# Will this change to a Trainium2 kernel pass its check?

The kernel runs 3 model parts in a row (fnetb, mingru, cerebras) on the 8 cores of one Trainium2 chip. It is written with Tile and Bass and kept as a source tree under src/, which a build step joins into one file. The check builds it, runs it in the instruction-level simulator with the race detector on, and compares the outputs with a reference. The source before the change passes.

## The change

~~~diff
--- a/src/cerebras/mix.py
+++ b/src/cerebras/mix.py
@@ -3,10 +3,10 @@
 from src.cerebras.spread import SLOTS, weight_left
 from src.common.env import ACT, ALU, P
 from src.common.turns import turn_blocks
-def weighted_sum(env, head, bank):
-    values, spread = env.get("values", "spread_p")
+def weighted_sum(env, head):
+    values, spread = env.get("values"), env.get("spread_p")[head]
     quads = SLOTS[head] // 4
-    ps = env.arena.bank("mix", bank, [P])
+    ps = env.arena.bank("mix", head, [P])
     for q in range(quads):
         for j in range(4):
             for group in range(4):
@@ -14,18 +14,16 @@
                 env.nc.tensor.matmul(ps[group * 32 : (group + 1) * 32, :], weight_left(spread, head, group, q, j),
                                      values[quad // QUADS][:, quad % QUADS, j, :], start=q == 0 and j == 0,
                                      stop=q == quads - 1 and j == 3)
-    return ps
+    env.live.setdefault("sums", {})[head] = ps
 def mix(env):
     nc, take = env.nc, env.arena.take
-    v, new, inverse = env.get("v", "new_weights", "inverse")
+    v, new, inverse, sums = env.get("v", "new_weights", "inverse", "sums")
     out, turned, every = take("cerebras.mix"), take("cerebras.mix_turned"), take("cerebras.all_mix")
     parity = env.consts.parity(nc.vector)
     with env.exchange.open(every[:]) as port:
         for head in range(2):
-            ps = weighted_sum(env, head, 2 + head)
-            nc.vector.scalar_tensor_tensor(v[:, head, :], v[:, head, :], new[head][:], ps[:], ALU.mult, ALU.add)
-            nc.scalar.activation(out[:, head, :], v[:, head, :], ACT.Copy, scale=inverse[head][:])
-        for head in range(2):
+            nc.vector.scalar_tensor_tensor(v[:, head, :], v[:, head, :], new[head][:], sums[head][:], ALU.mult, ALU.add)
+            nc.vector.tensor_scalar(out[:, head, :], v[:, head, :], inverse[head][:], None, ALU.mult)
             t = turn_blocks(env, 6 + head, [out[:, head, :]])
             if head == 0:
                 nc.vector.tensor_copy(turned[:, bass.ds(parity * 64, P)], t[:, 0, :])
--- a/src/cerebras/norms.py
+++ b/src/cerebras/norms.py
@@ -23,7 +23,7 @@
     x = env.get("all_x2")[:].rearrange("p r n -> p (r n)")
     normed, h = take("cerebras.normed_m"), take("cerebras.h_m")
     cols = [slice(i * 384, (i + 1) * 384) for i in range(4)]
-    moments, rstd = mean_and_rstd(env, [x[:, c] for c in cols], EPS)
+    moments, rstd = mean_and_rstd(env, [x[:, c] for c in cols], EPS, mark="x2")
     center(env, [normed[:, c] for c in cols], [x[:, c] for c in cols], moments, rstd)
     turn_out(env, normed[:], [h[:, m, :] for m in range(BLOCKS)], 0, "cerebras_g_m", "cerebras_b_m")
     env.put(cerebras_h_m=h)
--- a/src/cerebras/out_proj.py
+++ b/src/cerebras/out_proj.py
@@ -12,7 +12,7 @@
         accumulate(env, ps[:], [(heads[:, h * P : (h + 1) * P], w_o[:, h, :]) for h in range(HEADS)])
         add_rows(env, ps[:], env.consts.row("cerebras_b_o"))
         own = x[:, bass.ds((env.consts.number(nc.vector) % 4) * COLS, COLS)]
-        nc.vector.tensor_tensor(short[:], ps[:], own, ALU.add)
+        env.marks.set("mix", nc.vector.tensor_tensor(short[:], ps[:], own, ALU.add))
         port.all_gather(short[:])
         nc.vector.tensor_tensor(x2[:], ps[:], own, ALU.add)
         nc.gpsimd.tensor_tensor(x2[:], x2[:], env.get("bias_down")[:], ALU.add)
--- a/src/cerebras/plan.py
+++ b/src/cerebras/plan.py
@@ -13,7 +13,8 @@
     "w_up": ("wa", 18432, [4, CORE_HIDDEN], BF16, BLOCKS // 4),
     "w_down": ("wa", 0, [2, WIDTH], BF16, HIDDEN_BLOCKS // 2),
     "spread_q": ("wb", 0, [6144], BF16),
-    "spread_p": ("wb", 12288, [6144], BF16),
+    "spread_p0": ("wb", 12288, [4096], BF16),
+    "spread_p1": ("wb", 20480, [2048], BF16),
     "w_o": ("wb", 24576, [BLOCKS, COLS], BF16),
     "head_bias": ("const", 6144, [2, 2], F32),
     "head_rows": ("const", 6176, [2, 128], BF16),
@@ -24,7 +25,7 @@
     "v": ("act", 4096, [2, 128], F32),
     "scratch": ("act", 5120, [128], F32),
     "h": ("act", 6144, [2, BLOCKS, 128], BF16),
-    "weights": ("act", 12288, [2, 4, 4, 32], BF16),
+    "weights": ("act", 12288, [4, 4, 32], BF16, 2),
     "mix": ("act", 14336, [2, 128], BF16),
     "mix_turned": ("act", 14848, [COLS], BF16),
     "all_mix": ("act", 15360, [8, COLS], BF16),
--- a/src/cerebras/scores.py
+++ b/src/cerebras/scores.py
@@ -1,26 +1,23 @@
 from src.cerebras.spread import SLOTS, left, spread_query_view
 from src.common.env import ALU, P
 def clear_spread(env):
-    spread_q, spread_p = env.arena.take("cerebras.spread_q"), env.arena.take("cerebras.spread_p")
-    env.nc.vector.memset(spread_q[:], 0.0)
-    env.nc.vector.memset(spread_p[:], 0.0)
+    spread_q, spread_p = env.arena.take("cerebras.spread_q"), [env.arena.take(f"cerebras.spread_p{i}") for i in range(2)]
+    for tile in (spread_q, *spread_p):
+        env.nc.vector.memset(tile[:], 0.0)
     env.put(spread_q=spread_q, spread_p=spread_p)
 def spread_query(env):
     q, spread = env.get("q", "spread_q")
     for head in range(2):
         own = q[:, head, :].rearrange("p (g c) -> p g c", g=4)[:, :, : SLOTS[head]]
         env.nc.vector.tensor_copy(spread_query_view(spread, head), own)
-def scores(env):
+def scores(env, head):
     keys, spread = env.get("keys", "spread_q")
-    out = []
-    for head in range(2):
-        ps = env.arena.bank("scores", 2 + head, [P])
-        for slot in range(SLOTS[head]):
-            for group in range(4):
-                env.nc.tensor.matmul(ps[group * 32 : (group + 1) * 32, :], left(spread, head, group, slot),
-                                     keys[head][:, group * SLOTS[head] + slot, :], start=slot == 0, stop=slot == SLOTS[head] - 1)
-        out.append(ps)
-    env.put(scores=out)
+    ps = env.arena.bank("scores", 2 + head, [P])
+    for slot in range(SLOTS[head]):
+        for group in range(4):
+            env.nc.tensor.matmul(ps[group * 32 : (group + 1) * 32, :], left(spread, head, group, slot),
+                                 keys[head][:, group * SLOTS[head] + slot, :], start=slot == 0, stop=slot == SLOTS[head] - 1)
+    env.live.setdefault("scores", {})[head] = ps
 def new_scores(env):
     nc = env.nc
     q, k = env.get("q", "k")
@@ -29,7 +26,7 @@
     for head in range(2):
         ps = env.arena.bank("new", 6 + head, [P])
         nc.tensor.matmul(ps[:], q[:, head, :], k[:, head, :], start=True, stop=True)
-        score = env.arena.small("new_score", [1])
+        score = env.arena.small(f"new_score_{head}", [1])
         nc.vector.scalar_tensor_tensor(scratch[:], ps[:], 1.0, env.consts.ident32[:], ALU.mult, ALU.mult, accum_out=score[:])
         out.append(score)
     env.put(new_scores=out)
--- a/src/cerebras/softmax.py
+++ b/src/cerebras/softmax.py
@@ -1,32 +1,30 @@
 from src.cerebras.spread import SLOTS, spread_weight_view
 from src.common.env import ACT, ALU, BF16, P
-def softmax(env):
-    nc, small = env.nc, env.arena.small
-    scores, new = env.get("scores", "new_scores")
-    weights = env.arena.take("cerebras.weights")
-    new_weights, inverse = [], []
-    for head in range(2):
-        peak, fresh, total = small("peak", [1]), small("fresh", [1]), small("total", [1])
-        nc.vector.reduce_max(peak[:], scores[head][:], axis=env.axis_x)
-        nc.vector.tensor_scalar(peak[:], peak[:], new[head][:], -1.0, ALU.max, ALU.mult)
-        fourfold = scores[head][:].rearrange("p (i j) -> p j i", j=4).unsqueeze(2).broadcast_to([P, 4, 4, 32])
-        nc.scalar.activation(weights[:, head], fourfold, ACT.Exp, bias=peak[:], accum_out=total[:])
-        nc.scalar.activation(fresh[:], new[head][:], ACT.Exp, bias=peak[:])
-        nc.vector.scalar_tensor_tensor(total[:], total[:], 0.25, fresh[:], ALU.mult, ALU.add)
-        nc.vector.reciprocal(total[:], total[:])
-        new_weights.append(fresh)
-        inverse.append(total)
-    env.put(weights=weights, new_weights=new_weights, inverse=inverse)
-def spread_weights(env):
+def softmax(env, head):
     nc = env.nc
-    weights, spread = env.get("weights", "spread_p")
-    for head in range(2):
-        turned = env.arena.bank("weights", 4 + head, [4, P], BF16)
-        for j in range(4):
-            nc.tensor.transpose(turned[:, j, :], weights[:, head, j].rearrange("p d i -> p (d i)"), env.consts.ident[:])
-        n = SLOTS[head]
-        for s in range(4):
-            own = turned[s * 32 : (s + 1) * 32].rearrange("p j (g c) -> p g c j", g=4)[:, :, s:n:4, :]
-            out = spread_weight_view(spread, head, s)
-            nc.vector.tensor_copy(out, own) if s % 2 else nc.scalar.activation(out, own, ACT.Copy)
+    small = lambda name: env.arena.small(f"{name}_{head}", [1])
+    scores, new = env.get("scores")[head], env.get("new_scores")[head]
+    if head == 0:
+        env.put(weights=[env.arena.take("cerebras.weights", i) for i in range(2)], new_weights={}, inverse={})
+    weights = env.get("weights")[head]
+    peak, fresh, total = small("peak"), small("fresh"), small("total")
+    nc.vector.reduce_max(peak[:], scores[:], axis=env.axis_x)
+    nc.vector.tensor_scalar(peak[:], peak[:], new[:], -1.0, ALU.max, ALU.mult)
+    fourfold = scores[:].rearrange("p (i j) -> p j i", j=4).unsqueeze(2).broadcast_to([P, 4, 4, 32])
+    nc.scalar.activation(weights[:], fourfold, ACT.Exp, bias=peak[:], accum_out=total[:])
+    nc.scalar.activation(fresh[:], new[:], ACT.Exp, bias=peak[:])
+    nc.vector.scalar_tensor_tensor(total[:], total[:], 0.25, fresh[:], ALU.mult, ALU.add)
+    nc.vector.reciprocal(total[:], total[:])
+    env.get("new_weights")[head] = fresh
+    env.get("inverse")[head] = total
+def spread_weights(env, head):
+    nc = env.nc
+    weights, spread = env.get("weights")[head], env.get("spread_p")[head]
+    turned = env.arena.bank("weights", 4 + head, [4, P], BF16)
+    for j in range(4):
+        nc.tensor.transpose(turned[:, j, :], weights[:, j].rearrange("p d i -> p (d i)"), env.consts.ident[:])
+    for s in range(4):
+        own = turned[s * 32 : (s + 1) * 32].rearrange("p j (g c) -> p g c j", g=4)[:, :, s : SLOTS[head] : 4, :]
+        out = spread_weight_view(spread, head, s)
+        nc.scalar.activation(out, own, ACT.Copy) if head else nc.vector.tensor_copy(out, own)
 
--- a/src/cerebras/spread.py
+++ b/src/cerebras/spread.py
@@ -10,10 +10,10 @@
     return tile[:, at : at + 32]
 def spread_weight_view(tile, head, s):
     quads = SLOTS[head] // 4
-    first = tile[s * 32 : (s + 1) * 32, START[head] + s : START[head] + s + 1]
+    first = tile[s * 32 : (s + 1) * 32, s : s + 1]
     partitions = list(first.ap)[0]
     return bass.AP(first.tensor, first.offset, [list(partitions), [quads * 128, 4], [132, quads], [32, 4]])
 def weight_left(tile, head, group, quad, j):
-    at = START[head] + ((group * (SLOTS[head] // 4) + quad) * 4 + j) * 32
+    at = ((group * (SLOTS[head] // 4) + quad) * 4 + j) * 32
     return tile[:, at : at + 32]
 
--- a/src/common/consts.py
+++ b/src/common/consts.py
@@ -2,14 +2,15 @@
 from concourse import bass
 from concourse.masks import make_identity
 from src.common.env import BF16, CORES, F32, P
-from src.common.vectors import COLUMNS, EARLY_ROWS, ROWS, count, load_vectors
+from src.common.vectors import COLUMNS, EARLY_ROWS, FIRST_COLUMNS, ROWS, count, load_vectors
 BEFORE, NOT_BEFORE, ODD, EVEN = 0, 3, 6, 7
 PLAN = {
     "ident": ("const", 0, [P], BF16),
     "ident32": ("const", 256, [P], F32),
     "ones": ("const", 768, [P], BF16),
     "place_row": ("const", 1024, [9], F32),
-    "columns": ("const", 1088, [count(COLUMNS)], F32),
+    "columns_a": ("const", 1088, [count(COLUMNS[:FIRST_COLUMNS])], F32),
+    "columns_b": ("const", 1152, [count(COLUMNS[FIRST_COLUMNS:])], F32),
     "rows": ("const", 1536, [sum(n for _, n in ROWS)], BF16),
     "minus_half": ("const", 7520, [1], F32),
     "place_short": ("const", 7552, [9], BF16),
@@ -40,9 +41,9 @@
         self.load_place()
         self.vectors = load_vectors(env, nc.scalar)
     def column(self, name, block=0, n=1):
-        first, size = self.vectors.where[name]
+        columns, first, size = self.vectors.where[name]
         assert block + n <= size
-        return self.vectors.columns[:, first + block : first + block + n]
+        return columns[:, first + block : first + block + n]
     def row(self, name, first=0, n=None):
         rows, start, size = self.vectors.where[name]
         n = size - first if n is None else n
--- /dev/null
+++ b/src/common/tables.py
@@ -0,0 +1,4 @@
+def load_table(env, function):
+    spot = env.arena.small("table", [1])
+    env.nc.scalar.activation(spot[:], env.consts.ident32[:, 0:1], function)
+
--- a/src/common/turns.py
+++ b/src/common/turns.py
@@ -9,17 +9,15 @@
 def turn_out(env, row, outs, bank, gain, bias=None):
     nc, column = env.nc, env.consts.column
     blocks = len(outs)
-    half = (blocks + 1) // 2
-    for start in (0, half):
-        part = range(start, min(start + half, blocks))
-        turned = turn_blocks(env, bank + start // half, [row[:, every(blocks, m)] for m in part])
-        for m in part:
-            scale, shift = column(gain, m), column(bias, m) if bias else None
-            source = turned[:, m - start, :]
-            if m % 2:
-                nc.scalar.activation(outs[m], source, ACT.Identity, bias=shift if bias else 0.0, scale=scale)
-            elif bias:
-                nc.vector.tensor_scalar(outs[m], source, scale, shift, ALU.mult, ALU.add)
-            else:
-                nc.vector.tensor_scalar(outs[m], source, scale, None, ALU.mult)
+    turned = [env.arena.bank("turn", bank + i, [(blocks + 1) // 2, P], BF16) for i in range(2)]
+    for m, out in enumerate(outs):
+        source = turned[m % 2][:, m // 2, :]
+        nc.tensor.transpose(source, row[:, every(blocks, m)], env.consts.ident[:])
+        scale, shift = column(gain, m), column(bias, m) if bias else None
+        if m % 2:
+            nc.scalar.activation(out, source, ACT.Identity, bias=shift if bias else 0.0, scale=scale)
+        elif bias:
+            nc.vector.tensor_scalar(out, source, scale, shift, ALU.mult, ALU.add)
+        else:
+            nc.vector.tensor_scalar(out, source, scale, None, ALU.mult)
 
--- a/src/common/vectors.py
+++ b/src/common/vectors.py
@@ -1,5 +1,5 @@
 from types import SimpleNamespace
-from src.common.env import BF16, P
+from src.common.env import ACT, BF16, P
 from src.common.products import every
 COLUMNS = (
     ("fnetb_g_a0", 6), ("fnetb_b_a0", 6), ("fnetb_b_m0up", 12),
@@ -12,6 +12,7 @@
 )
 HEADS = ("cerebras_b_q", "cerebras_b_k")
 EARLY_ROWS = (("fnetb_g_b0", 768), ("fnetb_b_b0", 768))
+FIRST_COLUMNS = 2
 def count(columns):
     return sum(n for _, n in columns)
 def load_vectors(env, engine):
@@ -31,19 +32,20 @@
     with env.tc.tile_critical(done={(sem, 16 * len(loads)): [tile[:] for tile in (*tiles, heads)]}):
         for out, in_ in loads:
             engine.dma_start(out=out, in_=in_).then_inc(sem, 16)
-    return SimpleNamespace(where=where, heads=heads, columns=None)
-def spread_columns(env, bank):
+    return SimpleNamespace(where=where, heads=heads)
+def spread_columns(env, bank, first, last):
     nc, v = env.nc, env.consts.vectors
-    ps = env.arena.bank("columns", bank, [count(COLUMNS)])
+    total = count(COLUMNS[first:last])
+    ps = env.arena.bank("columns", bank, [total])
+    tile = env.arena.take("const.columns_a" if first == 0 else "const.columns_b")
     at = 0
-    for name, n in COLUMNS:
-        row, start, size = v.where[name]
-        v.where[name] = (at, n)
+    for name, n in COLUMNS[first:last]:
+        row, begin, size = v.where[name]
         for k in range(n):
-            nc.tensor.matmul(ps[:, at + k : at + k + 1], row[:, start:][:, every(n, k, 0, size)], env.consts.ones[:, :1], start=True, stop=True)
+            nc.tensor.matmul(ps[:, at + k : at + k + 1], row[:, begin:][:, every(n, k, 0, size)], env.consts.ones[:, :1], start=True, stop=True)
+        v.where[name] = (tile, at, n)
         at += n
-    v.columns = env.arena.take("const.columns")
-    nc.vector.tensor_copy(v.columns[:], ps[:])
+    nc.vector.tensor_copy(tile[:], ps[:])
 def turn_heads(env, bank):
     turned = env.arena.bank("heads", bank, [2, 3], dtype=BF16)
     env.nc.tensor.transpose(turned[:].rearrange("p v h -> p (v h)"), env.consts.vectors.heads[:], env.consts.ident[:6, :6])
@@ -55,5 +57,5 @@
     for first in range(0, n, step):
         ps = env.arena.bank("spread_row", bank, [step])
         nc.tensor.matmul(ps[:], env.consts.ones[:], env.consts.row(name, first, step), start=True, stop=True)
-        nc.vector.tensor_copy(out[:, first : first + step], ps[:])
+        nc.scalar.activation(out[:, first : first + step], ps[:], ACT.Copy)
 
--- a/src/fnetb/block.py
+++ b/src/fnetb/block.py
@@ -9,7 +9,9 @@
     for i, (f, slots) in enumerate(own_first(HIDDEN_BLOCKS, OWN_FIRST)):
         ps = env.arena.bank("up", i % 4, [slots.stop - slots.start, P])
         accumulate(env, ps[:], [(w_up[k][:, every(HIDDEN_BLOCKS, f)], x1[:, slots, k * P : (k + 1) * P]) for k in range(BLOCKS)])
-        nc.scalar.activation(hidden[:, f, slots, :], ps[:], ACT.Gelu_apprx_tanh, bias=c.column("fnetb_b_m0up", f))
+        done = nc.scalar.activation(hidden[:, f, slots, :], ps[:], ACT.Gelu_apprx_tanh, bias=c.column("fnetb_b_m0up", f))
+        if i == OWN_FIRST:
+            env.marks.set("x1", done)
     env.put(hidden=hidden)
 def down(env):
     x1, hidden, w_down = env.get("x1", "hidden", "fnetb_w_down")
--- a/src/mingru/block.py
+++ b/src/mingru/block.py
@@ -13,7 +13,9 @@
             accumulate(env, ps[-1][:], [(w[k][:, every(HIDDEN_BLOCKS, f)], h[:, slots, k * P : (k + 1) * P]) for k in range(BLOCKS)])
         out = hidden[:, f, slots, :]
         nc.scalar.activation(out, ps[0][:], ACT.Silu)
-        nc.vector.tensor_tensor(out, ps[1][:], out, ALU.mult)
+        gated = nc.vector.tensor_tensor(out, ps[1][:], out, ALU.mult)
+        if i == OWN_FIRST:
+            env.marks.set("h_m", gated)
     env.put(hidden=hidden)
 def down(env):
     x1, hidden, w_down = env.get("mingru_x1", "hidden", "mingru_w_down")
--- a/src/mingru/recurrence.py
+++ b/src/mingru/recurrence.py
@@ -27,7 +27,9 @@
             nc.scalar.activation(k, gate[:, 0, :], ACT.Tanh, bias=bias[:, c : c + 1], scale=0.5)
             nc.gpsimd.tensor_scalar(f, k, -0.5, 0.5, ALU.mult, ALU.add)
             nc.gpsimd.tensor_scalar(k, k, 0.5, 0.5, ALU.mult, ALU.add)
-            nc.vector.scalar_tensor_tensor(f, update[:, 0, :], consts.column("mingru_b_u", c), f, ALU.add, ALU.mult)
+            gated = nc.vector.scalar_tensor_tensor(f, update[:, 0, :], consts.column("mingru_b_u", c), f, ALU.add, ALU.mult)
+            if (slot, c) == (OTHER, 0):
+                env.marks.set("h", gated)
             if before:
                 scans(*before)
             before = (c, slot)
--- a/src/schedule.py
+++ b/src/schedule.py
@@ -3,13 +3,15 @@
 from src.cerebras import norms as cerebras_norms
 from src.cerebras.cache import load_keys, load_values, turn_keys
 from src.cerebras.hand_over import hand_over
-from src.cerebras.mix import mix
+from src.cerebras.mix import mix, weighted_sum
 from src.cerebras.out_proj import out_proj as cerebras_out
 from src.cerebras.qkv import key, query, value
 from src.cerebras.scores import clear_spread, new_scores, scores, spread_query
 from src.cerebras.softmax import softmax, spread_weights
+from src.common.env import ACT
 from src.common.outputs import store_columns, store_tokens
-from src.common.vectors import spread_columns
+from src.common.tables import load_table
+from src.common.vectors import COLUMNS, FIRST_COLUMNS, spread_columns
 from src.fnetb import block as fnetb_block
 from src.fnetb import loads as fnetb_loads
 from src.fnetb.norm_a import norm_a
@@ -29,74 +31,89 @@
     return lambda env: load_values(env, range(first, last))
 def hold(mark):
     return lambda env: env.stream.hold(mark)
+def table(function):
+    return lambda env: load_table(env, function)
 STAGES = (
     ("f.load", fnetb_loads.load_transform),
     ("short", lambda env: env.stream.shorten()),
     ("f.load", fnetb_loads.load_up),
+    ("f.turn", turn_time),
+    ("f.mix_time", mix_time),
+    ("f.columns", lambda env: spread_columns(env, 7, 0, FIRST_COLUMNS)),
+    ("f.mix_width", mix_width),
+    ("f.rows", fnetb_loads.spread_rows),
+    ("f.norm_a", norm_a),
+    ("f.columns", lambda env: spread_columns(env, 7, FIRST_COLUMNS, len(COLUMNS))),
+    ("table", table(ACT.Gelu_apprx_tanh)),
+    ("f.up", fnetb_block.up),
+    ("hold", hold("x1")),
     ("f.load", fnetb_loads.load_down),
     ("m.load", mingru_loads.load_gates),
-    ("f.turn", turn_time),
-    ("f.mix_time", mix_time),
-    ("f.mix_width", mix_width),
-    ("f.columns", lambda env: spread_columns(env, 7)),
-    ("c.load", keys_in(0, 4)),
-    ("m.load", mingru_loads.load_side_and_out),
-    ("c.load", keys_in(4, 7)),
-    ("f.norm_a", norm_a),
-    ("f.rows", fnetb_loads.spread_rows),
+    ("f.down", fnetb_block.down),
     ("c.bias", cerebras_loads.pick_biases),
     ("m.place", lambda env: env.consts.spread_place(7)),
-    ("f.up", fnetb_block.up),
-    ("f.down", fnetb_block.down),
-    ("c.keys", keys_turned(0, "aaaaaa")),
     ("f.norm_b", norm_b),
-    ("m.load", mingru_loads.load_gate_up),
-    ("m.load", mingru_loads.load_down),
+    ("hold", hold("f.sums")),
+    ("m.load", mingru_loads.load_side_and_out),
+    ("c.load", keys_in(0, 2)),
+    ("table", table(ACT.Silu)),
     ("m.norm_a", mingru_norms.norm_a),
     ("m.scans", local_scans),
+    ("hold", hold("h")),
+    ("c.load", keys_in(2, 7)),
+    ("m.load", mingru_loads.load_gate_up),
     ("m.share_ends", share_ends),
     ("m.side", side_branch),
     ("m.weigh", weigh_scans),
-    ("c.keys", keys_turned(6, "aaaa")),
+    ("c.keys", keys_turned(0, "aaaaaa")),
     ("m.start", start_states),
-    ("hold", hold("ends")),
-    ("c.load", keys_in(7, 8)),
-    ("c.load", cerebras_loads.load_q),
     ("m.finish", finish_scans),
     ("m.out", out_proj),
     ("hold", hold("m.sums")),
+    ("m.load", mingru_loads.load_down),
+    ("c.keys", keys_turned(6, "aaaaa")),
+    ("m.norm_m", mingru_norms.norm_m),
+    ("m.gate_up", mingru_block.gate_up),
+    ("hold", hold("h_m")),
+    ("c.load", keys_in(7, 10)),
+    ("c.load", cerebras_loads.load_q),
     ("c.load", cerebras_loads.load_kv),
-    ("c.keys", keys_turned(10, "aaaaa")),
-    ("m.norm_m", mingru_norms.norm_m),
-    ("c.load", keys_in(8, 12)),
-    ("c.load", values_in(0, 3)),
-    ("f.store", lambda env: store_tokens(env, 0, env.get("y0")[:])),
-    ("m.gate_up", mingru_block.gate_up),
     ("c.clear", clear_spread),
     ("m.down", mingru_block.down),
     ("c.clear", cerebras_norms.clear_slots),
     ("c.hand_over", hand_over),
-    ("c.keys", keys_turned(15, "adadadada")),
+    ("c.keys", keys_turned(11, "adadad")),
+    ("hold", hold("y1")),
+    ("c.load", keys_in(10, 12)),
+    ("c.keys", keys_turned(17, "adadada")),
     ("c.norm_a", cerebras_norms.norm_a),
     ("hold", hold("x")),
-    ("c.load", values_in(3, 9)),
+    ("c.load", values_in(0, 12)),
     ("c.load", cerebras_loads.load_out),
-    ("c.load", values_in(9, 12)),
-    ("c.load", cerebras_loads.load_up),
     ("c.bias", cerebras_loads.spread_bias_down),
     ("c.query", query),
     ("c.query", spread_query),
-    ("c.scores", scores),
     ("c.key", key),
     ("c.new", new_scores),
+    ("table", table(ACT.Exp)),
+    ("c.scores", lambda env: scores(env, 0)),
+    ("c.scores", lambda env: scores(env, 1)),
+    ("c.softmax", lambda env: softmax(env, 0)),
     ("c.value", value),
+    ("c.softmax", lambda env: softmax(env, 1)),
+    ("c.weights", lambda env: spread_weights(env, 0)),
+    ("c.weights", lambda env: spread_weights(env, 1)),
+    ("table", table(ACT.Gelu_apprx_tanh)),
+    ("c.mix", lambda env: weighted_sum(env, 0)),
+    ("c.mix", lambda env: weighted_sum(env, 1)),
+    ("c.mix", mix),
+    ("f.store", lambda env: store_tokens(env, 0, env.get("y0")[:])),
+    ("c.out", cerebras_out),
+    ("hold", hold("mix")),
+    ("c.load", cerebras_loads.load_up),
     ("c.load", cerebras_loads.load_down),
-    ("c.softmax", softmax),
-    ("c.weights", spread_weights),
-    ("c.mix", mix),
-    ("c.out", cerebras_out),
+    ("c.norm_m", cerebras_norms.norm_m),
     ("m.store", lambda env: store_tokens(env, 1, env.get("y1")[:])),
-    ("c.norm_m", cerebras_norms.norm_m),
     ("c.up", cerebras_block.up),
     ("c.down", cerebras_block.down),
     ("c.store", lambda env: store_columns(env, 2, env.get("y2")[:], env.arena.take("cerebras.box"))),
~~~

## Review

The change moves loads, holds, banks and tiles around. Which files does src/ contain, so that the arena can be located?

~~~text
$ wc -l src/*
    1 src/NAME
  206 src/build.py
   26 src/cerebras/block.py
   51 src/cerebras/cache.py
   30 src/cerebras/config.py
    5 src/cerebras/hand_over.py
   37 src/cerebras/loads.py
   36 src/cerebras/mix.py
   29 src/cerebras/norms.py
   19 src/cerebras/out_proj.py
   42 src/cerebras/plan.py
   29 src/cerebras/qkv.py
   35 src/cerebras/scores.py
   31 src/cerebras/softmax.py
   18 src/cerebras/spread.py
   41 src/common/arena.py
   71 src/common/consts.py
   24 src/common/env.py
   65 src/common/exchange.py
   31 src/common/halves.py
   35 src/common/norms.py
   11 src/common/ordering.py
   14 src/common/outputs.py
   14 src/common/products.py
   37 src/common/stream.py
   24 src/common/turns.py
   58 src/common/vectors.py
   23 src/fnetb/block.py
   17 src/fnetb/config.py
   22 src/fnetb/loads.py
   14 src/fnetb/norm_a.py
   13 src/fnetb/norm_b.py
   21 src/fnetb/plan.py
   36 src/fnetb/transform.py
   24 src/main.py
   26 src/mingru/block.py
   45 src/mingru/chain.py
   22 src/mingru/config.py
   11 src/mingru/loads.py
   15 src/mingru/norms.py
   14 src/mingru/out_proj.py
   33 src/mingru/plan.py
   56 src/mingru/recurrence.py
  108 src/schedule.py
 1520 total
~~~

The listing shows src/common/arena.py at 41 lines. How does the arena place tiles and banks, and what do its take, bank and small functions do with a name that is taken twice?

~~~text
$ cat -n src/common/arena.py | sed -n '1,41p'
1	from math import prod
2	from concourse import bass
3	from src.common.env import BF16, F32, P
4	ZONES = {
5	    "const": (0, 8192),
6	    "key": (8192, 49152),
7	    "val": (57344, 49152),
8	    "wa": (106496, 36864),
9	    "wb": (143360, 36864),
10	    "act": (180224, 30720),
11	}
12	BANK_BYTES = 2048
13	BANKS = 8
14	SIZE = {BF16: 2, F32: 4}
15	class Arena:
16	    def __init__(self, tc, stack, plans):
17	        self.sbuf = stack.enter_context(tc.tile_pool(name="arena", bufs=1))
18	        self.psum = stack.enter_context(tc.tile_pool(name="banks", bufs=1, space=bass.MemoryType.PSUM))
19	        self.small_pool = stack.enter_context(tc.tile_pool(name="small", bufs=2))
20	        self.plan = {f"{layer}.{name}": spec for layer, plan in plans.items() for name, spec in plan.items()}
21	        for name, (zone, at, shape, dtype, *copies) in self.plan.items():
22	            need = prod(shape) * SIZE[dtype] * (copies[0] if copies else 1)
23	            assert at % 32 == 0 and at + need <= ZONES[zone][1], f"{name} does not fit in zone {zone}: {at} + {need}"
24	        self.serial = 0
25	    def label(self, name):
26	        self.serial += 1
27	        return f"{name.replace('.', '_')}_{self.serial}"
28	    def take(self, name, copy=0, parts=P):
29	        zone, at, shape, dtype, *copies = self.plan[name]
30	        assert copy < (copies[0] if copies else 1)
31	        offset = ZONES[zone][0] + at + copy * prod(shape) * SIZE[dtype]
32	        label = self.label(name)
33	        return self.sbuf.tile([parts, *shape], dtype, name=label, tag=label, offset=offset)
34	    def take_all(self, name):
35	        return [self.take(name, i) for i in range(self.plan[name][4])]
36	    def bank(self, name, bank, shape=(512,), dtype=F32, parts=P):
37	        assert prod(shape) * SIZE[dtype] <= (BANKS - bank) * BANK_BYTES
38	        label = self.label(f"ps_{name}")
39	        return self.psum.tile([parts, *shape], dtype, name=label, tag=label, offset=bank * BANK_BYTES)
40	    def small(self, tag, shape, dtype=F32, parts=P):
41	        return self.small_pool.tile([parts, *shape], dtype, name=tag, tag=tag)
~~~

The arena gives fixed offsets under a fresh label at each take, while small uses one tag per name with two buffers. How many columns do COLUMNS hold, so that columns_b at byte 1152 of zone const stays below the rows at 1536?

~~~text
$ cat -n src/common/vectors.py | sed -n '1,58p'
1	from types import SimpleNamespace
2	from src.common.env import BF16, P
3	from src.common.products import every
4	COLUMNS = (
5	    ("fnetb_g_a0", 6), ("fnetb_b_a0", 6), ("fnetb_b_m0up", 12),
6	    ("mingru_g_a", 6), ("mingru_b_u", 6), ("mingru_b_f", 6), ("mingru_g_m", 6),
7	    ("cerebras_g_a", 12), ("cerebras_b_a", 12),
8	    ("cerebras_g_m", 12), ("cerebras_b_m", 12), ("cerebras_b_up", 6),
9	)
10	ROWS = (
11	    ("fnetb_b_m0down", 768), ("mingru_b_o", 768), ("cerebras_b_o", 192), ("cerebras_b_v", 384), ("cerebras_b_down", 192),
12	)
13	HEADS = ("cerebras_b_q", "cerebras_b_k")
14	EARLY_ROWS = (("fnetb_g_b0", 768), ("fnetb_b_b0", 768))
15	def count(columns):
16	    return sum(n for _, n in columns)
17	def load_vectors(env, engine):
18	    ins, take = env.ins, env.arena.take
19	    where, loads, tiles = {}, [], []
20	    for tile, names in (("const.column_rows", [(name, n * P) for name, n in COLUMNS]), ("const.rows", ROWS), ("const.early_rows", EARLY_ROWS)):
21	        tile = take(tile, parts=1)
22	        tiles.append(tile)
23	        at = 0
24	        for name, n in names:
25	            loads.append((tile[:, at : at + n], ins[name].rearrange("(o n) -> o n", o=1)))
26	            where[name] = (tile, at, n)
27	            at += n
28	    heads = take("const.heads", parts=6)
29	    loads += [(heads[3 * i : 3 * i + 3, :], ins[name].rearrange("(h e) -> h e", e=P)) for i, name in enumerate(HEADS)]
30	    sem = env.tc.alloc_semaphore("vectors")
31	    with env.tc.tile_critical(done={(sem, 16 * len(loads)): [tile[:] for tile in (*tiles, heads)]}):
32	        for out, in_ in loads:
33	            engine.dma_start(out=out, in_=in_).then_inc(sem, 16)
34	    return SimpleNamespace(where=where, heads=heads, columns=None)
35	def spread_columns(env, bank):
36	    nc, v = env.nc, env.consts.vectors
37	    ps = env.arena.bank("columns", bank, [count(COLUMNS)])
38	    at = 0
39	    for name, n in COLUMNS:
40	        row, start, size = v.where[name]
41	        v.where[name] = (at, n)
42	        for k in range(n):
43	            nc.tensor.matmul(ps[:, at + k : at + k + 1], row[:, start:][:, every(n, k, 0, size)], env.consts.ones[:, :1], start=True, stop=True)
44	        at += n
45	    v.columns = env.arena.take("const.columns")
46	    nc.vector.tensor_copy(v.columns[:], ps[:])
47	def turn_heads(env, bank):
48	    turned = env.arena.bank("heads", bank, [2, 3], dtype=BF16)
49	    env.nc.tensor.transpose(turned[:].rearrange("p v h -> p (v h)"), env.consts.vectors.heads[:], env.consts.ident[:6, :6])
50	    return turned
51	def spread_row(env, name, out, bank):
52	    nc = env.nc
53	    n = out.shape[1]
54	    step = 384 if n % 384 == 0 else n
55	    for first in range(0, n, step):
56	        ps = env.arena.bank("spread_row", bank, [step])
57	        nc.tensor.matmul(ps[:], env.consts.ones[:], env.consts.row(name, first, step), start=True, stop=True)
58	        nc.vector.tensor_copy(out[:, first : first + step], ps[:])
~~~

The lists sum to 24 + 24 + 54 = 102 columns; columns_b is 90 floats, 1152 + 360 = 1512, below the rows at 1536. spread_p0 and spread_p1 fit 12288 to 24576 of wb. How does cache.py place each raw key chunk, and which chunk does each of the 24 turns read?

~~~text
$ cat -n src/cerebras/cache.py | sed -n '1,51p'
1	from concourse import bass
2	from src.common.env import ACT, P
3	from src.common.turns import turn_blocks
4	QUADS = 4
5	FULL = 8
6	KEY_CHUNKS = (8, 4)
7	RAW = [("raw_key", 0), ("raw_key", 1), ("raw_key", 2), ("raw_key", 3), ("raw_val", 0), ("raw_val", 1), ("raw_val", 2),
8	       ("raw_key", 0), ("raw_val", 0), ("raw_val", 1), ("raw_val", 2), ("raw_wa", 0)]
9	def one_head(env, source, shared):
10	    parity = env.consts.parity(env.nc.sync)
11	    if shared:
12	        return source[bass.ds(parity * 64, 64), 1:2, :, :].rearrange("n o t e -> (n o) t e")
13	    return source[:, bass.ds(parity * 2, 1), :, :].rearrange("n o t e -> (n o) t e")
14	def load_values(env, chunks):
15	    n = 4 * QUADS
16	    for chunk in chunks:
17	        tile = env.arena.take("cerebras.values", chunk)
18	        env.live.setdefault("values", {})[chunk] = tile
19	        shared = chunk >= FULL
20	        first = n * (chunk - FULL * shared)
21	        head = one_head(env, env.ins["cerebras_v_past"], shared)[first : first + n]
22	        rows = head.rearrange("(g s) (i j) e -> s i g (j e)", s=4, j=4)
23	        env.stream.load(tile, [(tile[s * 32 : (s + 1) * 32].rearrange("p g j e -> p g (j e)"), rows[s]) for s in range(4)])
24	def load_keys(env, chunks):
25	    for chunk in chunks:
26	        name, slot = RAW[chunk]
27	        tile = env.arena.take(f"cerebras.{name}", slot)
28	        env.live.setdefault("raw_keys", {})[chunk] = tile
29	        shared = chunk >= KEY_CHUNKS[0]
30	        head = one_head(env, env.ins["cerebras_k_past"], shared)
31	        if shared:
32	            first = 16 * (chunk - KEY_CHUNKS[0])
33	            pieces = [(tile[h * 64 : (h + 1) * 64], head[:, h * 64 + first : h * 64 + first + 16, :]) for h in range(2)]
34	        else:
35	            pieces = [(tile[:], head[:, 16 * chunk : 16 * (chunk + 1), :])]
36	        env.stream.load(tile, pieces)
37	def turn_keys(env, groups, engines):
38	    keys, raw = env.live.setdefault("keys", {}), env.get("raw_keys")
39	    for group, engine in zip(groups, engines, strict=True):
40	        chunk, half = divmod(group, 2)
41	        head = int(chunk >= KEY_CHUNKS[0])
42	        if head not in keys:
43	            keys[head] = env.arena.take(("cerebras.keys_full", "cerebras.keys_shared")[head])
44	        turned = turn_blocks(env, 6 + group % 2, [raw[chunk][:, 8 * half + t, :] for t in range(8)], "keys")
45	        first = 8 * (group - 2 * KEY_CHUNKS[0] * head)
46	        if head:
47	            out = keys[1][:].rearrange("p n (h t) -> p h n t", h=2)[:, :, :, first : first + 8]
48	            source = turned[:].rearrange("p t (h n) -> p h n t", h=2)
49	        else:
50	            out, source = keys[0][:, :, first : first + 8], turned[:].rearrange("p t n -> p n t")
51	        env.nc.vector.tensor_copy(out, source) if engine == "d" else env.nc.scalar.activation(out, source, ACT.Copy)
~~~

RAW puts chunks 5 and 9 both at raw_val slot 1; the changed order takes chunk 9 in keys_in(7, 10) before turn 11 reads the second half of chunk 5. Which page and lines of docs treat pool.tile with an offset and say when an earlier tile on those bytes ends?

~~~text
$ grep -rnE 'pool\.tile\(.*offset|tile\(.*offset=|`offset=|offset=N|tiles? at (fixed|the same|chosen) (offset|bytes)' docs
(library or docs, not printed)
~~~

The grep pointed to docs/trainium-docs/programming-models/02-tile.md lines 29 to 65, a table row and a section on tile offsets; the section speaks of waits on the first write. What does that section say of an access to the older tile once the newer one has been written?

~~~text
$ cat -n docs/trainium-docs/programming-models/02-tile.md | sed -n '26,72p'
(library or docs, not printed)
~~~

Per that section an overlapping tile's first write waits for the last use of the tiles written earlier, so the load of chunk 9 waits for turn 11. The order in which the scheduler takes instructions decides whether a blocked load can block others. What does 02-tile.md say of scheduling, program order and the deadlock report?

~~~text
$ grep -rnE 'SwitchCoreId|Deadlock|deadlock|scheduler|program order|manual_schedule|tile_critical' docs/trainium-docs/programming-models/02-tile.md
(library or docs, not printed)
~~~

The grep pointed to 02-tile.md lines 110 and 184 to 208: the default scheduler picks an order itself, but in a manual_schedule region the engines given in engines=, or all of them where it is left out, keep the written order; one deadlock is named there. Does run in src/schedule.py fix the order for the engines?

~~~text
$ cat -n src/schedule.py | sed -n '81,108p'
81	    ("hold", hold("x")),
82	    ("c.load", values_in(3, 9)),
83	    ("c.load", cerebras_loads.load_out),
84	    ("c.load", values_in(9, 12)),
85	    ("c.load", cerebras_loads.load_up),
86	    ("c.bias", cerebras_loads.spread_bias_down),
87	    ("c.query", query),
88	    ("c.query", spread_query),
89	    ("c.scores", scores),
90	    ("c.key", key),
91	    ("c.new", new_scores),
92	    ("c.value", value),
93	    ("c.load", cerebras_loads.load_down),
94	    ("c.softmax", softmax),
95	    ("c.weights", spread_weights),
96	    ("c.mix", mix),
97	    ("c.out", cerebras_out),
98	    ("m.store", lambda env: store_tokens(env, 1, env.get("y1")[:])),
99	    ("c.norm_m", cerebras_norms.norm_m),
100	    ("c.up", cerebras_block.up),
101	    ("c.down", cerebras_block.down),
102	    ("c.store", lambda env: store_columns(env, 2, env.get("y2")[:], env.arena.take("cerebras.box"))),
103	)
104	def run(env):
105	    with env.tc.manual_schedule():
106	        for name, stage in STAGES:
107	            with env.nc.named_scope(name):
108	                stage(env)
~~~

Do later tensor instructions pass a blocked load?

~~~text
$ cat -n docs/trainium-docs/programming-models/02-tile.md | sed -n '140,212p'
(library or docs, not printed)
~~~

run opens manual_schedule without engines, so each engine keeps the written order; on the lines read, turn 11 needs no load written after chunk 9. f.rows now precedes norm_a. Which banks do the fnetb stages hold, and does norm_a read a PSUM tile that spread_rows would have to wait for?

~~~text
$ grep -rnE 'bank|spread|ps\b|ps\[|small|mixed|x_own|turn_|def |OWN_FIRST|half_sums|add_halves|\b(sums|center|mean_and_rstd)' src/fnetb
src/fnetb/config.py:10:OWN_FIRST = 6
src/fnetb/norm_a.py:3:from src.common.norms import center, mean_and_rstd
src/fnetb/norm_a.py:4:from src.common.turns import turn_out
src/fnetb/norm_a.py:6:def norm_a(env):
src/fnetb/norm_a.py:7:    x, x1, normed = env.get("mixed_x"), env.arena.take("fnetb.x1"), env.arena.take("fnetb.normed")
src/fnetb/norm_a.py:9:        moments, rstd = mean_and_rstd(env, x, EPS)
src/fnetb/norm_a.py:10:        center(env, [normed[:, c * CHUNK : (c + 1) * CHUNK] for c in range(2)], x, moments, rstd)
src/fnetb/norm_a.py:12:        turn_out(env, normed[:], outs, 0, "fnetb_g_a0", "fnetb_b_a0")
src/fnetb/plan.py:8:    "x_own": ("key", 38912, [WIDTH], BF16),
src/fnetb/plan.py:9:    "mixed": ("key", 40448, [BLOCKS, 256], BF16),
src/fnetb/block.py:2:from src.common.halves import OWN, half_sums
src/fnetb/block.py:4:from src.fnetb.config import BLOCKS, CHUNK, HIDDEN_BLOCKS, OWN_FIRST
src/fnetb/block.py:5:def up(env):
src/fnetb/block.py:9:    for i, (f, slots) in enumerate(own_first(HIDDEN_BLOCKS, OWN_FIRST)):
src/fnetb/block.py:10:        ps = env.arena.bank("up", i % 4, [slots.stop - slots.start, P])
src/fnetb/block.py:11:        accumulate(env, ps[:], [(w_up[k][:, every(HIDDEN_BLOCKS, f)], x1[:, slots, k * P : (k + 1) * P]) for k in range(BLOCKS)])
src/fnetb/block.py:12:        nc.scalar.activation(hidden[:, f, slots, :], ps[:], ACT.Gelu_apprx_tanh, bias=c.column("fnetb_b_m0up", f))
src/fnetb/block.py:14:def down(env):
src/fnetb/block.py:16:    def part(out, slot, cols):
src/fnetb/block.py:18:    def rest(out, cols):
src/fnetb/block.py:23:    env.put(fnetb_sums=half_sums(env, "fnetb.mine", "fnetb.theirs", part, rest))
src/fnetb/loads.py:2:from src.common.vectors import spread_row
src/fnetb/loads.py:3:def load_transform(env):
src/fnetb/loads.py:13:    env.put(time=time, x=x, width=width, x_own=env.consts.x_own)
src/fnetb/loads.py:14:def load_up(env):
src/fnetb/loads.py:16:def load_down(env):
src/fnetb/loads.py:18:def spread_rows(env):
src/fnetb/loads.py:20:    spread_row(env, "fnetb_g_b0", gain, 6)
src/fnetb/loads.py:21:    spread_row(env, "fnetb_b_b0", bias, 7)
src/fnetb/norm_b.py:2:from src.common.halves import add_halves
src/fnetb/norm_b.py:3:from src.common.norms import mean_and_rstd
src/fnetb/norm_b.py:5:def norm_b(env):
src/fnetb/norm_b.py:9:    env.marks.set("f.sums", add_halves(env, own, theirs, total))
src/fnetb/norm_b.py:10:    moments, rstd = mean_and_rstd(env, [total[:, c * CHUNK : (c + 1) * CHUNK] for c in range(2)], EPS)
src/fnetb/transform.py:3:from src.common.turns import turn_blocks
src/fnetb/transform.py:5:def turn_time(env):
src/fnetb/transform.py:9:        ps = turn_blocks(env, i, [time[:, i, every(TIME_BLOCKS, k)] for k in range(TIME_BLOCKS)])
src/fnetb/transform.py:10:        nc.vector.tensor_copy(turned[:, :, i * P : (i + 1) * P], ps[:])
src/fnetb/transform.py:12:def mix_time(env):
src/fnetb/transform.py:15:    sums = [env.arena.bank("mix", 2 + j, [2, 256]) for j in range(3)]
(51 lines in all)
~~~

spread_rows takes banks 6 and 7; norm_a reads mixed_x, and mix_time holds banks 2 to 4; the lines of mix_width were cut off. Which banks does mix_width leave mixed_x in, and does bank 6 or 7 belong to it, so that spread_rows ahead of norm_a would stall?

~~~text
$ cat -n src/fnetb/transform.py | sed -n '5,36p'
5	def turn_time(env):
6	    nc, time = env.nc, env.get("time")
7	    turned = env.arena.take("fnetb.turned_time")
8	    for i in range(2):
9	        ps = turn_blocks(env, i, [time[:, i, every(TIME_BLOCKS, k)] for k in range(TIME_BLOCKS)])
10	        nc.vector.tensor_copy(turned[:, :, i * P : (i + 1) * P], ps[:])
11	    env.put(turned_time=turned)
12	def mix_time(env):
13	    nc = env.nc
14	    x, turned = env.get("x", "turned_time")
15	    sums = [env.arena.bank("mix", 2 + j, [2, 256]) for j in range(3)]
16	    for k in range(TIME_BLOCKS):
17	        for m in range(BLOCKS):
18	            nc.tensor.matmul(sums[m // 2][:, m % 2, :], x[k // 2][:, k % 2, every(BLOCKS, m)], turned[:, k, :],
19	                             start=k == 0 and m % 2 == 0, stop=k == TIME_BLOCKS - 1 and m % 2 == 1)
20	    mixed = env.arena.take("fnetb.mixed")
21	    for j in range(3):
22	        nc.vector.tensor_copy(mixed[:, 2 * j : 2 * j + 2, :P], sums[j][:, :, :P])
23	        nc.scalar.activation(mixed[:, 2 * j : 2 * j + 2, P:], sums[j][:, :, P:], ACT.Copy, scale=-1.0)
24	    env.put(mixed=mixed)
25	def mix_width(env):
26	    x_own, mixed, width = env.get("x_own", "mixed", "width")
27	    outs = [env.arena.bank("width", 5 + c) for c in range(2)]
28	    cols = [slice(c * CHUNK, (c + 1) * CHUNK) for c in range(2)]
29	    for m in range(BLOCKS):
30	        for i in range(2):
31	            for c in range(2):
32	                env.nc.tensor.matmul(outs[c][:, :CHUNK], mixed[:, m, i * P : (i + 1) * P], width[m // 2][:, i, m % 2, cols[c]],
33	                                     start=m == 0 and i == 0, stop=False)
34	    for c in range(2):
35	        env.nc.tensor.matmul(outs[c][:, :CHUNK], env.consts.ident[:], x_own[:, cols[c]], start=False, stop=True)
36	    env.put(mixed_x=[out[:, :CHUNK] for out in outs])
~~~

mix_width leaves mixed_x in banks 5 and 6, and spread_row now writes bank 6 before norm_a has read it, with its copy-out on the scalar engine by the change. Which engines carry out mean_and_rstd and center in src/common/norms.py, and does one of them stand behind that copy-out?

~~~text
$ cat -n src/common/norms.py | sed -n '1,35p'
1	from src.common.env import ACT, ALU, P
2	from src.common.turns import turn_out
3	def inverse_root(env, square, eps):
4	    nc = env.nc
5	    rstd = env.arena.small("rstd", [1])
6	    nc.vector.tensor_scalar(rstd[:], square, eps, None, ALU.add)
7	    nc.gpsimd.tensor_tensor(rstd[:], rstd[:], env.consts.minus_half[:], ALU.pow)
8	    return rstd
9	def mean_and_rstd(env, chunks, eps, mark=None):
10	    nc, arena = env.nc, env.arena
11	    stats = arena.small("stats", [len(chunks), 6])
12	    for i, chunk in enumerate(chunks):
13	        first = nc.vector.bn_stats(stats[:, i, :], chunk)
14	        if mark and i == 0:
15	            env.marks.set(mark, first)
16	    moments = arena.small("moments", [2])
17	    nc.vector.bn_aggr(moments[:], stats[:])
18	    return moments, inverse_root(env, moments[:, 1:2], eps)
19	def center(env, outs, chunks, moments, rstd):
20	    nc = env.nc
21	    shift = env.arena.small("shift", [1])
22	    nc.vector.scalar_tensor_tensor(shift[:], moments[:, 0:1], -1.0, rstd[:], ALU.mult, ALU.mult)
23	    for i, (out, chunk) in enumerate(zip(outs, chunks)):
24	        if i % 2:
25	            nc.scalar.activation(out, chunk, ACT.Identity, bias=shift[:], scale=rstd[:])
26	        else:
27	            nc.vector.tensor_scalar(out, chunk, moments[:, 0:1], rstd[:], ALU.subtract, ALU.mult)
28	def rms_columns(env, row, normed, out, gain, bank, eps):
29	    nc = env.nc
30	    width = row.shape[1]
31	    total = env.arena.small("squares", [1])
32	    nc.scalar.activation(normed, row, ACT.Square, scale=float(width) ** -0.5, accum_out=total[:])
33	    rstd = inverse_root(env, total[:], eps)
34	    nc.vector.tensor_scalar(normed, row, rstd[:], None, ALU.mult)
35	    turn_out(env, normed, out, bank, gain)
~~~

center reads the second chunk, which mix_width left in bank 6, with nc.scalar.activation on line 25, so that read does stand behind the scalar copy-out that spread_row now issues first. Bank 6 thus closes a cycle under manual_schedule. The open question is whether the check on the changed kernel reports that cycle.

## Verdict

1. The change moves f.rows ahead of norm_a in STAGES and moves spread_row's copy-out from nc.vector to nc.scalar.
2. Before, norm_a was written first: mix_width's banks 5 and 6 (transform.py 27, 36) had been read when spread_rows took banks 6 and 7 (fnetb/loads.py 20-21).
3. Now spread_row's first matmul for fnetb_g_b0 writes bank 6 while norm_a's read of mixed_x is still to come. By the page on tile offsets, that write waits for the last use of the older tile.
4. That use includes center on chunk 1, nc.scalar.activation (norms.py 25). run (schedule.py 105) keeps the written order on every engine, so it stands behind spread_row's scalar copy-out, which waits for the matmul. Cycle: matmul, copy-out, center, matmul. This weighs most: the build likely stops with a deadlock.
5. Chunks 5 and 9 share raw_val slot 1, and chunk 9 is taken before turn 11. Its load waits for that turn; no line read shows turn 11 needing a load written after chunk 9, but hand_over was not read, so this is likely only a stall.
6. Closed by offsets: columns_b ends at 1512, below rows at 1536; spread_p0 ends at 20480, spread_p1 at 24576; weights ends at 14336.
7. Open: the small pool's room for the added tags, the late y0 store's queue, value's banks, and the recurrence and h marks.

Forecast: deadlock.

## The check

~~~text
tile_stack_fnetb_mingru_cerebras.py: 43 modules, 1379 lines
E   concourse.bass_interp.DeadlockException: Deadlock detected!
E   Tile ps_spread_row_35_348 (needed by I-349, InstMatmult from src/common/vectors.py:59) is waiting for a slot of tag 'ps_spread_row_35' (without tag= or offset=, a tile's tag is its name) of pool 'banks' (bufs=1); live tiles on the bytes of that tag's free slots: ps_width_32_318.
E   If tiles on the same bytes must be live at the same time, give one of them other bytes, for example with offset= or a larger ring window.
Core 0 deadlocked waiting for tile slot ps_spread_row_35_348 (space=PSUM, bytes=262144, tag=Some("ps_spread_row_35_banks_98")) in I-349
(cores stuck: [0]; every core's waits and its program are in check.log)
1 failed
~~~

## Finding the cause

The check confirmed the deadlock: ps_spread_row_35 waits for the bytes of ps_width_32, which is live. A change of bank would leave f.rows where it is. What do lines 14 to 22 of src/fnetb/loads.py read exactly, and which tiles do gain and bias come from?

~~~text
$ cat -n src/fnetb/loads.py | sed -n '14,22p'
14	def load_up(env):
15	    env.put(fnetb_w_up=env.stream.rows("fnetb.w_up", "fnetb_w_m0up"))
16	def load_down(env):
17	    env.put(fnetb_w_down=env.stream.rows("fnetb.w_down", "fnetb_w_m0down"))
18	def spread_rows(env):
19	    gain, bias = env.arena.take("fnetb.gain"), env.arena.take("fnetb.bias")
20	    spread_row(env, "fnetb_g_b0", gain, 6)
21	    spread_row(env, "fnetb_b_b0", bias, 7)
22	    env.put(fnetb_gain=gain, fnetb_bias=bias)
~~~

A bank other than 6 is sought for the gain row. Which lines of src/ take PSUM banks, so that a bank free between mix_time and norm_a can be chosen?

~~~text
$ grep -rnE '\.bank\(|turn_blocks\(|turn_out\(|spread_row\(|rms_columns\(|turn_heads\(|spread_columns\(|spread_place\(' src
src/schedule.py:42:    ("f.columns", lambda env: spread_columns(env, 7, 0, FIRST_COLUMNS)),
src/schedule.py:46:    ("f.columns", lambda env: spread_columns(env, 7, FIRST_COLUMNS, len(COLUMNS))),
src/schedule.py:54:    ("m.place", lambda env: env.consts.spread_place(7)),
src/common/halves.py:11:            ps = env.arena.bank("other", 2 + c)
src/common/halves.py:20:        ps = env.arena.bank("own", 4 + c)[:, :CHUNK]
src/common/consts.py:65:    def spread_place(self, bank):
src/common/consts.py:69:        ps = arena.bank("place", bank, [9])
src/common/vectors.py:36:def spread_columns(env, bank, first, last):
src/common/vectors.py:39:    ps = env.arena.bank("columns", bank, [total])
src/common/vectors.py:49:def turn_heads(env, bank):
src/common/vectors.py:50:    turned = env.arena.bank("heads", bank, [2, 3], dtype=BF16)
src/common/vectors.py:53:def spread_row(env, name, out, bank):
src/common/vectors.py:58:        ps = env.arena.bank("spread_row", bank, [step])
src/common/turns.py:3:def turn_blocks(env, bank, blocks, name="turn"):
src/common/turns.py:5:    turned = env.arena.bank(name, bank, [len(blocks), rows], BF16)
src/common/turns.py:9:def turn_out(env, row, outs, bank, gain, bias=None):
src/common/turns.py:12:    turned = [env.arena.bank("turn", bank + i, [(blocks + 1) // 2, P], BF16) for i in range(2)]
src/common/norms.py:28:def rms_columns(env, row, normed, out, gain, bank, eps):
src/common/norms.py:35:    turn_out(env, normed, out, bank, gain)
src/fnetb/norm_a.py:12:        turn_out(env, normed[:], outs, 0, "fnetb_g_a0", "fnetb_b_a0")
src/fnetb/block.py:10:        ps = env.arena.bank("up", i % 4, [slots.stop - slots.start, P])
src/fnetb/loads.py:20:    spread_row(env, "fnetb_g_b0", gain, 6)
src/fnetb/loads.py:21:    spread_row(env, "fnetb_b_b0", bias, 7)
src/fnetb/transform.py:9:        ps = turn_blocks(env, i, [time[:, i, every(TIME_BLOCKS, k)] for k in range(TIME_BLOCKS)])
src/fnetb/transform.py:15:    sums = [env.arena.bank("mix", 2 + j, [2, 256]) for j in range(3)]
src/fnetb/transform.py:27:    outs = [env.arena.bank("width", 5 + c) for c in range(2)]
src/mingru/block.py:12:            ps.append(env.arena.bank("gate_up", bank, [slots.stop - slots.start, P]))
src/mingru/recurrence.py:8:    ps = env.arena.bank("project", bank, [slots.stop - slots.start, P])
src/mingru/norms.py:9:        rms_columns(env, row[:], env.arena.take(normed)[:], outs, gain, 0, EPS)
src/cerebras/mix.py:9:    ps = env.arena.bank("mix", head, [P])
src/cerebras/mix.py:27:            t = turn_blocks(env, 6 + head, [out[:, head, :]])
src/cerebras/block.py:8:        ps = env.arena.bank("up", 2 + f % 2, [P])
src/cerebras/block.py:19:            ps = env.arena.bank("down", 4 + c)
src/cerebras/block.py:23:    ps = env.arena.bank("sum", 0, [COLS])
src/cerebras/cache.py:44:        turned = turn_blocks(env, 6 + group % 2, [raw[chunk][:, 8 * half + t, :] for t in range(8)], "keys")
src/cerebras/scores.py:15:    ps = env.arena.bank("scores", 2 + head, [P])
src/cerebras/scores.py:27:        ps = env.arena.bank("new", 6 + head, [P])
src/cerebras/out_proj.py:11:        ps = env.arena.bank("out", 0, [COLS])
src/cerebras/loads.py:27:    heads = turn_heads(env, 7)
src/cerebras/loads.py:36:    spread_row(env, "cerebras_b_down", tile, 7)
(45 lines in all)
~~~

The message places the wait in I-349 of vectors.py line 59. Does check.log show the instructions that each engine was left waiting in, among them the scalar copy-out and center of norm_a?

~~~text
$ grep -rnE 'waiting for|deadlock|live tiles|ps_spread_row|ps_width' check.log
2:Core 0, ins I-350, InstActivation from src/common/vectors.py:60 deadlocked waiting for instruction I-349, InstMatmult from src/common/vectors.py:59 to complete in instruction I-350
3:Core 0, ins I-352, InstMatmult from src/common/vectors.py:59 deadlocked waiting for instruction I-349, InstMatmult from src/common/vectors.py:59 to start in instruction I-352
4:Core 0, ins I-353, InstActivation from src/common/vectors.py:60 deadlocked waiting for instruction I-352, InstMatmult from src/common/vectors.py:59 to complete in instruction I-353
5:Core 0, ins I-353, InstActivation from src/common/vectors.py:60 deadlocked waiting for instruction I-350, InstActivation from src/common/vectors.py:60 to start in instruction I-353
6:Core 0, ins I-355, InstMatmult from src/common/vectors.py:59 deadlocked waiting for instruction I-352, InstMatmult from src/common/vectors.py:59 to start in instruction I-355
7:Core 0, ins I-356, InstActivation from src/common/vectors.py:60 deadlocked waiting for instruction I-355, InstMatmult from src/common/vectors.py:59 to complete in instruction I-356
8:Core 0, ins I-356, InstActivation from src/common/vectors.py:60 deadlocked waiting for instruction I-353, InstActivation from src/common/vectors.py:60 to start in instruction I-356
9:Core 0, ins I-358, InstMatmult from src/common/vectors.py:59 deadlocked waiting for instruction I-355, InstMatmult from src/common/vectors.py:59 to start in instruction I-358
10:Core 0, ins I-359, InstActivation from src/common/vectors.py:60 deadlocked waiting for instruction I-358, InstMatmult from src/common/vectors.py:59 to complete in instruction I-359
11:Core 0, ins I-359, InstActivation from src/common/vectors.py:60 deadlocked waiting for instruction I-356, InstActivation from src/common/vectors.py:60 to start in instruction I-359
12:Core 0, ins I-378, InstActivation from src/common/norms.py:25 deadlocked waiting for instruction I-359, InstActivation from src/common/vectors.py:60 to start in instruction I-378
13:Core 0, ins I-381, InstMatmult from src/common/turns.py:15 deadlocked waiting for instruction I-378, InstActivation from src/common/norms.py:25 to complete in instruction I-381
14:Core 0, ins I-381, InstMatmult from src/common/turns.py:15 deadlocked waiting for instruction I-358, InstMatmult from src/common/vectors.py:59 to start in instruction I-381
15:Core 0, ins I-382, InstTensorScalarPtr from src/common/turns.py:20 deadlocked waiting for instruction I-381, InstMatmult from src/common/turns.py:15 to complete in instruction I-382
16:Core 0, ins I-383, InstMatmult from src/common/turns.py:15 deadlocked waiting for instruction I-378, InstActivation from src/common/norms.py:25 to complete in instruction I-383
17:Core 0, ins I-383, InstMatmult from src/common/turns.py:15 deadlocked waiting for instruction I-381, InstMatmult from src/common/turns.py:15 to start in instruction I-383
[cut]
~~~

check.log shows I-350, the scalar copy-out, waiting for I-349, and I-378, norms.py line 25, waiting behind the scalar copies to start. The bank list puts mix_time in banks 2 to 4 and norm_a's turn_out in 0 and 1. Does bank 4 for the gain row let the build and the run through?

The build stops because ps_spread_row_35 needs the bytes of ps_width_32, which is still live. mix_width (transform.py line 27) leaves mixed_x in banks 5 and 6, and spread_rows (fnetb/loads.py line 20) takes bank 6. The change put f.rows ahead of norm_a in STAGES and moved the copy-out of spread_row to the scalar engine. So the matmul I-349 waits for the last use of bank 6, which includes I-378, center's activation on the second chunk (norms.py line 25). Under manual_schedule I-378 cannot start before I-359, the last scalar copy-out of the rows, and that copy waits through I-358 and the matmuls written before it for I-349. The move of f.rows closed the cycle; before it, norm_a had been written first.

~~~diff
--- a/src/fnetb/loads.py
+++ b/src/fnetb/loads.py
@@ -17,7 +17,7 @@
     env.put(fnetb_w_down=env.stream.rows("fnetb.w_down", "fnetb_w_m0down"))
 def spread_rows(env):
     gain, bias = env.arena.take("fnetb.gain"), env.arena.take("fnetb.bias")
-    spread_row(env, "fnetb_g_b0", gain, 6)
+    spread_row(env, "fnetb_g_b0", gain, 4)
     spread_row(env, "fnetb_b_b0", bias, 7)
     env.put(fnetb_gain=gain, fnetb_bias=bias)
 
~~~

The build likely passes the scheduler, because the older tile in bank 4, the third sum of mix_time, is last read by copies written before mix_width. The rows stay ahead of norm_a and on the scalar engine. The run likely matches the reference; the room of the small pool and the late stores remain unproved.

~~~text
tile_stack_fnetb_mingru_cerebras.py: 43 modules, 1379 lines
Relative error of output 0 in the simulator: 3.581e-03
Relative error of output 1 in the simulator: 6.006e-03
Relative error of output 2 in the simulator: 7.166e-03
1 passed
~~~

## Why

The build stopped with a deadlock in Tile's scheduler. mix_width leaves mixed_x in PSUM banks 5 and 6, and the change put f.rows, whose gain row takes bank 6, ahead of norm_a. The matmul I-349 needed a slot on the bytes of ps_width_32, still live because center's scalar activation I-378 had yet to read it. I-378 stood behind spread_row's scalar copy-outs, which through the matmuls waited for I-349. With the gain row in bank 4 and nothing else altered, the check passed. The runs do not separate the move of f.rows from the move of the copy-out to the scalar engine.

In these runs, the gain row written ahead of norm_a failed in bank 6, which norm_a still had to read, and held in bank 4; before the change, bank 6 held with norm_a written first.

Read before the verdict: src/common/arena.py:1-41, src/common/vectors.py:1-58, src/cerebras/cache.py:1-51, docs/trainium-docs/programming-models/02-tile.md:26-72, src/schedule.py:81-108, docs/trainium-docs/programming-models/02-tile.md:140-212, src/fnetb/transform.py:5-36, src/common/norms.py:1-35.
